# Will this change to a Trainium2 kernel pass its check?

The kernel runs 3 model parts in a row (gemma, jetmoe, whisper) on the 8 cores of one Trainium2 chip. It is written with Tile and Bass and kept as a source tree under src/, which a build step joins into one file. The check builds it, runs it in the instruction-level simulator with the race detector on, and compares the outputs with a reference. The source before the change passes.

## The change

~~~diff
--- a/src/whisper/config.py
+++ b/src/whisper/config.py
@@ -11,6 +11,7 @@
 EPS = 1e-5
 SCALE = 0.125
 NA, NB, TC = 60, 36, 48
+IN_FLIGHT = 5
 LATE_IN_FLIGHT = 5
 LAST = 3
 OFFSETS = dict(
--- a/src/whisper/loads.py
+++ b/src/whisper/loads.py
@@ -2,7 +2,7 @@
 from src.common.base import P, ts
 from src.common.ordering import look_back
 from src.common.stream import in_steps, row, runs, tiles_of, whole
-from src.whisper.config import CW, D, LAST, LATE_IN_FLIGHT, NC, NF, NK, NM, UP
+from src.whisper.config import CW, D, IN_FLIGHT, LAST, LATE_IN_FLIGHT, NC, NF, NK, NM, UP
 def vectors(k):
     k.space.lay(k, "first", rowsA=[2, D], b_qkv=[1, 3 * CW], b_ck=[1, 320])
     k.space.lay(k, "first", rowsB=[4, D], rowsO=[3, CW], b_cv=[1, 320], b_cq=[1, CW], b_up=[1, UP])
@@ -36,14 +36,14 @@
     w_cq = whole(k.w_cq, runs(ins["w_cq"], NK))
     k.stream.load("whisper_x", [*first, *w_qkv])
     k.stream.load("whisper_rows", rest)
-    k.next_loads = [mem[0], *halves(k.w_ck, wck), *mem[1:6], *w_o]
-    k.v_loads = [w_cq, *halves(k.w_cv, wcv)]
+    k.next_loads = [mem[0], *halves(k.w_ck, wck), mem[1], *w_o, *mem[2:5]]
+    k.v_loads = [mem[5], w_cq, *halves(k.w_cv, wcv)]
 def load_next(k):
     look_back(k.nc, [k.X0, k.ST0])
-    k.stream.load("whisper_next", k.next_loads)
+    k.stream.load("whisper_next", k.next_loads, flight=IN_FLIGHT)
 def load_v(k, behind):
     look_back(k.nc, behind)
-    k.stream.load("whisper_v", k.v_loads)
+    k.stream.load("whisper_v", k.v_loads, flight=IN_FLIGHT)
 def load_late(k, behind):
     ins = k.ins
     look_back(k.nc, behind)
--- a/src/whisper/order.py
+++ b/src/whisper/order.py
@@ -71,8 +71,6 @@
     self_transposes(k)
     others["turn1"]()
     k.background.settle()
-    others["send_shared"]()
-    others["send0"]()
     self_scores(k, 0)
     self_scores(k, 1)
     evacuate_v(k)
@@ -84,6 +82,7 @@
     run("K01")
     self_mix(k, (0, 1))
     gather_mixO(k)
+    others["send_shared"]()
     self_transposes_c(k)
     run("T10 T11")
     self_scores(k, 2)
@@ -93,14 +92,11 @@
     run("T21")
     self_mix(k, (2,))
     gather_mixC(k)
-    others["send1"]()
+    others["send0"]()
     others["turn2"]()
     others["turn_rest"]()
     k.background.settle()
-    others["send2"]()
-    others["send_rest"]()
     others["open_root"]()
-    others["done"]()
     more_constants(k)
 def self_output(k):
     run = k.background.run
@@ -111,10 +107,14 @@
     k.res1 = residual(k, k.xb, 4, 0, "res1")
     load_v(k, [k.MO, k.MC])
     o_projection(k, lambda: run("K40"), lambda: run("norms"))
+    k.others["send1"]()
+    k.others["send2"]()
+    k.others["send_rest"]()
     run("M2 T50 K41")
     swap_k(k, 0, 4)
     run("T51 v_bias K50 K51 M4")
     fold_cq(k)
+    k.others["done"]()
     load_late(k, [k.X1, k.ST1])
 def value(k, f):
     k.background.run("V%d0 V%d1" % (f, f))
~~~

## Review

The diff moves the calls send_shared, send0, send1, send2, send_rest and done to later points in src/whisper/order.py, and reorders loads in src/whisper/loads.py. This read of src/whisper/order.py asks where the first of those calls and load_next stand.

~~~text
$ cat -n src/whisper/order.py | sed -n '1,80p'
1	from functools import partial
2	from src.common.arena import Space
3	from src.common.exchange import Exchange
4	from src.common.matmul import keep_warm
5	from src.common.plan import KV_BANKS_BESIDE_SCORES, WHISPER, WHISPER_BANKS, WHISPER_EARLY
6	from src.common.program import Layer
7	from src.common.steps import Background, run
8	from src.whisper.config import OFFSETS
9	from src.whisper.cross_attn import (
10	    cross_mix, cross_norm, cross_out, cross_scores, cross_softmax, cross_spread, cross_transpose, gather_cmix,
11	)
12	from src.whisper.cross_kv import conflicts, kv_units, swap_k, swap_v
13	from src.whisper.cross_query import (
14	    cross_q, cross_q_products, cross_q_tiles, cross_qc_tile, fold_cq, spread_cq, swap_cq,
15	)
16	from src.whisper.fold import ROWS
17	from src.whisper.loads import load_input, load_late, load_next, load_v, own_gain
18	from src.whisper.mlp import exchange_partials, final_residual, fold_up, gather_output, mlp, reduce_columns
19	from src.whisper.plan import input_tiles, remote_tiles
20	from src.whisper.again import take_again
21	from src.whisper.project import co_projection, input_columns, o_projection, residual
22	from src.whisper.self_attn import (
23	    evacuate_qk, evacuate_v, fold_qkv, gather_mixC, gather_mixO, project_qkv, self_mix, self_mix_transpose, self_scores,
24	    self_softmax, self_transposes, self_transposes_c, spread_qkv, swap_c,
25	)
26	from src.whisper.vectors import constants, feature_columns, late_constants, more_constants, row_tables
27	class Whisper(Layer):
28	    offsets = OFFSETS
29	    def __init__(self, program):
30	        super().__init__(program, "whisper", Space(program.arena, "whisper", WHISPER, WHISPER_BANKS))
31	        self.early_tile = partial(Space(program.arena, "whisper", WHISPER_EARLY, {}).tile, "early")
32	        self.work_tile = partial(self.tile, "work")
33	        self.mark = {}
34	        self.oT = None
35	        self.drips = []
36	def drip(k, n=1):
37	    for _ in range(min(n, len(k.drips))):
38	        k.drips.pop(0)()
39	def begin(k):
40	    own_gain(k)
41	def load(k):
42	    load_input(k)
43	    k.remote = remote_tiles(k)
44	    k.background = Background(k, kv_units(k), conflicts)
45	def open_exchange(k):
46	    k.ex = Exchange(k.net, [tile[:] for tile in k.remote], sends=19, lanes=1, stream="whisper", tally=True)
47	def take_input(k, exchange, summands, announce):
48	    x = input_columns(k, exchange, summands, announce)
49	    run(x, 1)
50	    k.lnA, out = feature_columns(k, k.rowsA, k.early_tile, "lnA", "columns", ROWS)
51	    out()
52	    run(x)
53	    constants(k)
54	    keep_warm(k, 10, 2)
55	def project_input(k):
56	    k.nc.scalar.preload_act_table_set("natural_log_exp_and_others")
57	    load_next(k)
58	    k.others["cut2"]()
59	    project_qkv(k, 0)
60	    project_qkv(k, 1)
61	    for i in range(3):
62	        fold_qkv(k, i)
63	    k.fold_qkv.split()
64	    project_qkv(k, 2)
65	    spread_qkv(k)
66	def self_attention(k):
67	    run, others = k.background.run, k.others
68	    evacuate_qk(k)
69	    swap_c(k)
70	    others["turn0"]()
71	    self_transposes(k)
72	    others["turn1"]()
73	    k.background.settle()
74	    others["send_shared"]()
75	    others["send0"]()
76	    self_scores(k, 0)
77	    self_scores(k, 1)
78	    evacuate_v(k)
79	    run("T00 T01")
80	    self_softmax(k, 0)
~~~

Lines 74-75 hold send_shared and send0 after settle at 73; the lines past 80 are not yet shown. This read continues in src/whisper/order.py past the hunks of the diff and asks which calls stand between the old and new places, and which background units run before and after load_v at the o_projection hunk.

~~~text
$ cat -n src/whisper/order.py | sed -n '80,159p'
80	    self_softmax(k, 0)
81	    self_softmax(k, 1)
82	    run("k_bias K00")
83	    self_mix_transpose(k, (0, 1))
84	    run("K01")
85	    self_mix(k, (0, 1))
86	    gather_mixO(k)
87	    self_transposes_c(k)
88	    run("T10 T11")
89	    self_scores(k, 2)
90	    self_softmax(k, 2)
91	    run("T20 K10 K11")
92	    self_mix_transpose(k, (2,))
93	    run("T21")
94	    self_mix(k, (2,))
95	    gather_mixC(k)
96	    others["send1"]()
97	    others["turn2"]()
98	    others["turn_rest"]()
99	    k.background.settle()
100	    others["send2"]()
101	    others["send_rest"]()
102	    others["open_root"]()
103	    others["done"]()
104	    more_constants(k)
105	def self_output(k):
106	    run = k.background.run
107	    row_tables(k)
108	    late_constants(k)
109	    run("own M0 K20 K21 T30 T31 T40 K30 K31 T41")
110	    k.background.settle()
111	    k.res1 = residual(k, k.xb, 4, 0, "res1")
112	    load_v(k, [k.MO, k.MC])
113	    o_projection(k, lambda: run("K40"), lambda: run("norms"))
114	    run("M2 T50 K41")
115	    swap_k(k, 0, 4)
116	    run("T51 v_bias K50 K51 M4")
117	    fold_cq(k)
118	    load_late(k, [k.X1, k.ST1])
119	def value(k, f):
120	    k.background.run("V%d0 V%d1" % (f, f))
121	    k.background.settle()
122	    swap_v(k, f, f + 1)
123	def cross_attention(k):
124	    bg, run, others = k.background, k.background.run, k.others
125	    bg.settle()
126	    swap_k(k, 4, 6)
127	    cross_q_products(k)
128	    spread_cq(k)
129	    cross_q(k)
130	    swap_cq(k)
131	    others["add0"]()
132	    others["add1"]()
133	    cross_q_tiles(k)
134	    bg.settle()
135	    k.kv_banks[:] = KV_BANKS_BESIDE_SCORES
136	    k.res2 = residual(k, k.x1f, 5, 2, "res2", more=6)
137	    cross_scores(k, 0)
138	    run("V00")
139	    cross_qc_tile(k)
140	    cross_softmax(k, 0)
141	    run("V01 V10")
142	    cross_scores(k, 1)
143	    run("V11")
144	    bg.settle()
145	    swap_v(k, 0, 2)
146	    value(k, 2)
147	    cross_softmax(k, 1)
148	    k.nc.scalar.preload_act_table_set("gelu_apprx_tanh_and_others")
149	    value(k, 3)
150	    value(k, 4)
151	    cross_norm(k, 0)
152	    value(k, 5)
153	def cross_mixing(k):
154	    for g in range(2):
155	        for j in range(2):
156	            cross_transpose(k, j, g)
157	    keep_warm(k, 1, 6)
158	    cross_mix(k, [(g, f) for g in range(2) for f in range(4)] + [(0, 4), (1, 4)])
159	    cross_norm(k, 1)
~~~

Lines 96-118, taken with the diff, show that done moves from line 103 past swap_k, M4 and fold_cq to just before load_late, and load_v at 112 now precedes the last sends. Following the names in the diff, this grep asks where others, send_shared, turn_rest, open_root and done, the loads' flight argument, and the load lists are defined or used.

~~~text
$ grep -rnE 'others|send_shared|send_rest|open_root|"done"|turn_rest|flight|IN_FLIGHT|next_loads|v_loads|def look_back' src
src/jetmoe/config.py:41:BESIDE = dict(dmas=4, flight=6)
src/jetmoe/order.py:9:    collect_ahead, fill_table, make_spread, send_ahead, send_shared, sum_ahead, turn_rest,
src/jetmoe/order.py:111:    k.ex.announce(send_shared(k))
src/jetmoe/order.py:122:def open_root(k):
src/jetmoe/order.py:124:def others(k, background, bank):
src/jetmoe/order.py:126:    def send_rest():
src/jetmoe/order.py:132:    def send_shared_rows():
src/jetmoe/order.py:146:    steps["turn_rest"] = lambda: background.play([turn_rest(k, bank)])
src/jetmoe/order.py:147:    steps.update(send_rest=send_rest, send_shared=send_shared_rows, add_ahead=add_ahead, done=k.ex.settle)
src/jetmoe/order.py:148:    return dict(steps, open_root=lambda: open_root(k))
src/jetmoe/ahead.py:36:def turn_rest(k, bank):
src/jetmoe/ahead.py:62:def send_shared(k):
src/jetmoe/loads.py:9:    k.stream.load("shared", [([k.ws], slices[0] + slices[1])], flight=BESIDE["flight"])
src/whisper/config.py:14:LATE_IN_FLIGHT = 5
src/whisper/order.py:56:    k.nc.scalar.preload_act_table_set("natural_log_exp_and_others")
src/whisper/order.py:58:    k.others["cut2"]()
src/whisper/order.py:67:    run, others = k.background.run, k.others
src/whisper/order.py:70:    others["turn0"]()
src/whisper/order.py:72:    others["turn1"]()
src/whisper/order.py:74:    others["send_shared"]()
src/whisper/order.py:75:    others["send0"]()
src/whisper/order.py:96:    others["send1"]()
src/whisper/order.py:97:    others["turn2"]()
src/whisper/order.py:98:    others["turn_rest"]()
src/whisper/order.py:100:    others["send2"]()
src/whisper/order.py:101:    others["send_rest"]()
src/whisper/order.py:102:    others["open_root"]()
src/whisper/order.py:103:    others["done"]()
src/whisper/order.py:124:    bg, run, others = k.background, k.background.run, k.others
src/whisper/order.py:131:    others["add0"]()
src/whisper/order.py:132:    others["add1"]()
src/whisper/order.py:148:    k.nc.scalar.preload_act_table_set("gelu_apprx_tanh_and_others")
src/whisper/order.py:168:    warm, others = partial(keep_warm, k), k.others
src/whisper/order.py:171:        others[name]()
src/whisper/loads.py:5:from src.whisper.config import CW, D, LAST, LATE_IN_FLIGHT, NC, NF, NK, NM, UP
src/whisper/loads.py:39:    k.next_loads = [mem[0], *halves(k.w_ck, wck), *mem[1:6], *w_o]
src/whisper/loads.py:40:    k.v_loads = [w_cq, *halves(k.w_cv, wcv)]
src/whisper/loads.py:43:    k.stream.load("whisper_next", k.next_loads)
src/whisper/loads.py:46:    k.stream.load("whisper_v", k.v_loads)
src/whisper/loads.py:59:    k.stream.load("whisper_late", loads, flight=LATE_IN_FLIGHT)
(48 lines in all)
~~~

The grep shows that the moved steps are built in others(k, background, bank) of src/jetmoe/order.py, lines 124-148, and that done is k.ex.settle of that layer. This read asks what each step sends or settles, and what open_root does with the exchange.

~~~text
$ cat -n src/jetmoe/order.py | sed -n '85,164p'
85	def before_routed(k):
86	    shared_products(k, 0)
87	    hs = [shared_activate(k, 0)]
88	    shared_products(k, 1)
89	    slot_scales_prepare(k)
90	    slot_scales(k)
91	    hs.append(shared_activate(k, 1))
92	    evacuate_gathered(k, (ND - 1,))
93	    shared_products(k, 2)
94	    shared_turn(k, 0, hs[0])
95	    evacuate_gathered(k, range(0, 4))
96	    shared_turn(k, 1, hs[1])
97	    hs.append(shared_activate(k, 2))
98	    evacuate_gathered(k, range(4, BLOCKS_BEFORE))
99	    shared_products(k, 3)
100	    shared_turn(k, 2, hs[2])
101	def routed(k):
102	    p = k.pipe
103	    keep_own_rows(k)
104	    gate_section(k, p)
105	    sent = shared_gather_send(k)
106	    load_window_starts(k)
107	    up_start_section(k, p)
108	    for arrival in sent:
109	        k.ex.announce(arrival)
110	    up_section(k, p)
111	    k.ex.announce(send_shared(k))
112	    down_section(k, p)
113	def send_first(k):
114	    k.ahead_sent = [send_ahead(k, 0, lane=False)]
115	def fallback(k, then):
116	    with k.tc.If(k.overflows > 0, preferred_fallthrough_block=True, label="overflow"):
117	        then(*recompute_dense(k))
118	def handed(k, m, tokens):
119	    return turned_pairs(k, m, tokens)
120	def announce_ahead(k):
121	    k.ex.announce(k.ahead_sent[0])
122	def open_root(k):
123	    k.ex_root = Exchange(k.net, [k.y[:]], sends=N_GROUPS * (TB - 1) + 1, lanes=1, stream="root")
124	def others(k, background, bank):
125	    steps, rows = {}, {}
126	    def send_rest():
127	        background.settle()
128	        k.ahead_sent.append(send_ahead(k, 1, lane=True))
129	    def send(g):
130	        background.settle()
131	        rows[g] = send_rows(k, g)
132	    def send_shared_rows():
133	        rows["shared"] = shared_rows_exchange(k)
134	    def add(g):
135	        if g == 0:
136	            k.ex.announce(rows["shared"])
137	        k.ex.announce(rows[g])
138	        background.play(sum_rows(k, g, bank))
139	    def add_ahead():
140	        k.ex.announce(k.ahead_sent[1])
141	        background.play(sum_ahead(k, bank))
142	    for g in range(N_GROUPS):
143	        steps[f"turn{g}"] = lambda g=g: background.play(turn_rows(k, g, bank))
144	        steps[f"send{g}"], steps[f"add{g}"] = (lambda g=g: send(g)), (lambda g=g: add(g))
145	    steps["cut2"] = lambda: cut_last(k)
146	    steps["turn_rest"] = lambda: background.play([turn_rest(k, bank)])
147	    steps.update(send_rest=send_rest, send_shared=send_shared_rows, add_ahead=add_ahead, done=k.ex.settle)
148	    return dict(steps, open_root=lambda: open_root(k))
149	def collections(k):
150	    parts = [lambda g=g, b=b: collect(k, g, b) for g in range(N_GROUPS) for b in range(1, TB)]
151	    return [*parts, lambda: collect_ahead(k)]
152	def collected(k):
153	    k.ex_root.root_arrived([k.y[:]])
154	    look_back(k.nc, [k.y])
155	    return [lambda _, b=b: store(k, b) for b in range(TB)]
~~~

The grep shows that src/whisper/loads.py line 40 defines v_loads and line 46 loads them; the diff moves mem[5] there and mem[2:5] behind w_o. This read asks which tiles mem[i] fill, in which order, and what load_late does around them.

~~~text
$ cat -n src/whisper/loads.py | sed -n '1,62p'
1	import concourse.bass as bass
2	from src.common.base import P, ts
3	from src.common.ordering import look_back
4	from src.common.stream import in_steps, row, runs, tiles_of, whole
5	from src.whisper.config import CW, D, LAST, LATE_IN_FLIGHT, NC, NF, NK, NM, UP
6	def vectors(k):
7	    k.space.lay(k, "first", rowsA=[2, D], b_qkv=[1, 3 * CW], b_ck=[1, 320])
8	    k.space.lay(k, "first", rowsB=[4, D], rowsO=[3, CW], b_cv=[1, 320], b_cq=[1, CW], b_up=[1, UP])
9	    def rows(tile, names):
10	        return [tile], [(tile[n : n + 1], row(k.ins[s][:])) for n, s in enumerate(names.split())]
11	    qkv = [k.b_qkv], [(k.b_qkv[:, ts(n, CW)], row(k.ins["b_" + s][:])) for n, s in enumerate("qkv")]
12	    first = [rows(k.rowsA, "g_a b_a"), qkv]
13	    rest = [rows(k.b_ck, "b_ck"), rows(k.rowsB, "g_c b_c g_m b_m"), rows(k.rowsO, "b_o b_co b_down")]
14	    return first, [*rest, rows(k.b_cv, "b_cv"), rows(k.b_cq, "b_cq"), rows(k.b_up, "b_up")]
15	def own_gain(k):
16	    k.own_g = k.tile("gain", "own_g", [CW // 2, 2])
17	    mine = k.ins["g_a"][bass.ds(k.program.rank("scalar") * CW, CW)]
18	    k.stream.aside(k.nc.scalar, [(k.own_g[:], mine.rearrange("(q m) -> q m", m=2))])
19	def load_input(k):
20	    ins = k.ins
21	    heads, own = (2, [P, 5, 320]), [P, NK, CW]
22	    first, rest = vectors(k)
23	    k.space.lay(k, "first", w_qkv=(3, own), w_ck=heads, mem=(NF, [P, D]), w_oO=[P, NC, CW], w_oC=[P, 2, CW])
24	    k.space.lay(k, "first", w_cq=own, w_cv=heads)
25	    k.space.lay(k, "wide", w_coO=[P, NC, CW], w_coC=[64, 4, CW])
26	    memr = tiles_of(ins["mem"])
27	    wck, wcv = runs(ins["w_ck"], NK), runs(ins["w_cv"], NK)
28	    wo = ins["w_o"][:, :].rearrange("(i r) c -> r i c", r=320)
29	    mem = [whole(k.mem[f], memr[:, f]) for f in range(NF)]
30	    def halves(tiles, src):
31	        return [whole(t, src[:, 5 * n : 5 * n + 5]) for n, t in enumerate(tiles)]
32	    w_qkv = [whole(w, runs(ins["w_" + s], NK)) for w, s in zip(k.w_qkv, "qkv")]
33	    mid = ins["w_o"][:, :].rearrange("(i r) c -> i r c", r=320)[:, 128:192].rearrange("i (s q) c -> i s (q c)", q=2)
34	    w_o = [([k.w_oO], [(k.w_oO[:, 0::2], wo[0:128]), (k.w_oO[:, 1::2], wo[192:320])])]
35	    w_o += [([k.w_oC], [(k.w_oC[:].rearrange("p q c -> p (q c)"), mid)])]
36	    w_cq = whole(k.w_cq, runs(ins["w_cq"], NK))
37	    k.stream.load("whisper_x", [*first, *w_qkv])
38	    k.stream.load("whisper_rows", rest)
39	    k.next_loads = [mem[0], *halves(k.w_ck, wck), *mem[1:6], *w_o]
40	    k.v_loads = [w_cq, *halves(k.w_cv, wcv)]
41	def load_next(k):
42	    look_back(k.nc, [k.X0, k.ST0])
43	    k.stream.load("whisper_next", k.next_loads)
44	def load_v(k, behind):
45	    look_back(k.nc, behind)
46	    k.stream.load("whisper_v", k.v_loads)
47	def load_late(k, behind):
48	    ins = k.ins
49	    look_back(k.nc, behind)
50	    k.space.lay(k, "late", w_up=[P, NK, UP], w_down=(LAST, [P, D]))
51	    k.w_down += [k.tile("late2", f"w_down{m}", [P, D]) for m in range(LAST, NM)]
52	    wco = ins["w_co"][:, :].rearrange("(i r) c -> r i c", r=320)
53	    wup = runs(ins["w_up"], NK)
54	    wdown = ins["w_down"][:, :].rearrange("(p m) c -> p m c", m=NM)
55	    loads = [
56	        ([k.w_coO], [(k.w_coO[:, 0::2], wco[0:128]), (k.w_coO[:, 1::2], wco[192:320])]), whole(k.w_coC, wco[128:192]),
57	        in_steps(k.w_up, wup, 2), *(whole(w, wdown[:, m]) for m, w in enumerate(k.w_down)),
58	    ]
59	    k.stream.load("whisper_late", loads, flight=LATE_IN_FLIGHT)
~~~

The diff, taken with the loads.py lines, shows that mem[2:5] now follow w_oO and w_oC and mem[5] heads load_v; order.py of jetmoe shows that done is settle of its exchange. Open hazards: T units reading a late mem tile, queue blocking, the exchange's semaphores and lanes, and memory shared with the sends' sources. From kv_units, imported at order.py 12: what do T units use, and what conflicts?

~~~text
$ cat -n src/whisper/cross_kv.py | sed -n '1,80p'
1	from src.common.base import ALU, BF16, F32, P, ts
2	from src.common.evacuate import copy, shifted
3	from src.common.matmul import accumulate, turn
4	from src.common.plan import KV_BANKS
5	from src.whisper.config import HF, NF, NK
6	from src.whisper.vectors import vector_units
7	ON_ACT = (1, 2)
8	def conflicts(pending, name):
9	    return pending[0] == "T" and name[0] != "T" and pending[1] == name[1]
10	def kv_units(k):
11	    nc = k.nc
12	    k.space.lay(k, "memT", memT=[P, NK, HF])
13	    k.space.lay(k, "remote", kn=[P, 2 * HF], kco=[P, HF], vn=[P, NF, 320])
14	    k.space.lay(k, "remote", F32, b_ckf=[P, 3])
15	    k.kv_banks = list(KV_BANKS)
16	    def bank():
17	        k.kv_banks.append(k.kv_banks.pop(0))
18	        return k.kv_banks[-1]
19	    k.next_bank = bank
20	    def frames(f):
21	        return slice(128 * f, 128 * f + 128)
22	    def transpose(f, half):
23	        def unit():
24	            pt = k.bank("memT", [P, 5, 128], BF16, turn=half)
25	            blocks = [k.mem[f][:, 5 * half + a :: NK] for a in range(5)]
26	            k.last = turn(nc, [pt[:, a, :] for a in range(5)], blocks, k.const.ident)
27	            dst = k.memT[:, 5 * half : 5 * half + 5, frames(f)]
28	            return lambda: copy(nc, "scalar" if half or f in ON_ACT else "vector", dst, pt[:])
29	        return unit
30	    def k_heads(f, n):
31	        cell = {}
32	        dst, bias = k.kn[:, HF * n + 128 * f : HF * n + 128 * f + 128], k.b_ckf[:, n : n + 1]
33	        cols = slice(192 * n, 192 * n + 128)
34	        def multiply(half):
35	            pairs = [(k.w_ck[half][:, a, cols], k.memT[:, 5 * half + a, frames(f)]) for a in range(5)]
36	            k.last = accumulate(nc, cell["ps"][:], pairs, start=half == 0, stop=half == 1)
37	        def first():
38	            cell["ps"] = k.bank(bank(), [P, 128])
39	            multiply(0)
40	        def second():
41	            multiply(1)
42	            return lambda: shifted(nc, "scalar" if n or f in ON_ACT else "vector", dst, cell["ps"][:], bias)
43	        def whole():
44	            first()
45	            return second()
46	        return first, second, whole
47	    def k_middle(f):
48	        def unit():
49	            ps = k.bank(bank(), [P, 128])
50	            for a in range(NK):
51	                for b in range(2):
52	                    nc.tensor.matmul(
53	                        ps[ts(b, 64), :], lhsT=k.w_ck[a // 5][:, a % 5, 128:192], rhs=k.memT[:, a, frames(f + b)],
54	                        start=a == 0, stop=a == NK - 1,
55	                    )
56	            def out():
57	                for b in range(2):
58	                    shifted(nc, "scalar", k.kco[0:64, frames(f + b)], ps[ts(b, 64), :], k.b_ckf[ts(b, 64), 2:3])
59	            return out
60	        return unit
61	    def v_frames(f):
62	        cell = {}
63	        def multiply(half):
64	            pairs = [(k.memT[:, 5 * half + a, frames(f)], k.w_cv[half][:, a, :]) for a in range(5)]
65	            k.last = accumulate(nc, cell["ps"][:], pairs, start=half == 0, stop=half == 1)
66	        def first():
67	            cell["ps"] = k.bank(bank(), [P, 320])
68	            multiply(0)
69	        def second():
70	            ps = cell["ps"]
71	            multiply(1)
72	            return lambda: nc.vector.tensor_tensor(out=k.vn[:, f, :], in0=ps[:], in1=k.b_cvb[:], op=ALU.add)
73	        return [first, second]
74	    k_bias, norms, own, v_bias = vector_units(k, bank)
75	    units = dict(k_bias=k_bias, norms=norms, own=own, v_bias=v_bias)
76	    for f in range(NF):
77	        v = v_frames(f)
78	        for n in range(2):
79	            units[f"T{f}{n}"] = transpose(f, n)
80	            for part, unit in zip(("a", "b", ""), k_heads(f, n)):
~~~

The others() steps at src/jetmoe/order.py lines 124-148 call send_rows, shared_rows_exchange, send_ahead and settle, whose bodies have not been shown. This grep asks where they and the load, settle, announce and flight routines of the exchange and stream are defined, and who else calls them.

~~~text
$ grep -rnE 'def (send_rows|shared_rows_exchange|send_ahead|settle|load|announce|root_arrived|turn_rest|sum_ahead|sum_rows|turn_rows|cut_last|swap_k|fold_cq|swap_c|lay)\b|class (Stream|Exchange|Network|Net|Background)|\.settle\b|look_back\(|flight' src
src/jetmoe/down.py:67:def cut_last(k):
src/jetmoe/config.py:41:BESIDE = dict(dmas=4, flight=6)
src/jetmoe/shared.py:64:def shared_rows_exchange(k):
src/jetmoe/order.py:127:        background.settle()
src/jetmoe/order.py:130:        background.settle()
src/jetmoe/order.py:147:    steps.update(send_rest=send_rest, send_shared=send_shared_rows, add_ahead=add_ahead, done=k.ex.settle)
src/jetmoe/order.py:154:    look_back(k.nc, [k.y])
src/jetmoe/ahead.py:36:def turn_rest(k, bank):
src/jetmoe/ahead.py:44:def send_ahead(k, i, lane):
src/jetmoe/ahead.py:70:def sum_ahead(k, bank):
src/jetmoe/loads.py:9:    k.stream.load("shared", [([k.ws], slices[0] + slices[1])], flight=BESIDE["flight"])
src/jetmoe/combine.py:5:def turn_rows(k, g, bank):
src/jetmoe/combine.py:16:def send_rows(k, g):
src/jetmoe/combine.py:19:def sum_rows(k, g, bank):
src/whisper/cross_kv.py:86:def swap_k(k, lo, hi):
src/whisper/mlp.py:123:    look_back(nc, [*(tile for tile in k.remote if tile is not k.OUT), *loaded])
src/whisper/order.py:41:def load(k):
src/whisper/order.py:73:    k.background.settle()
src/whisper/order.py:99:    k.background.settle()
src/whisper/order.py:110:    k.background.settle()
src/whisper/order.py:121:    k.background.settle()
src/whisper/order.py:125:    bg.settle()
src/whisper/order.py:134:    bg.settle()
src/whisper/order.py:144:    bg.settle()
src/whisper/order.py:172:    k.background.settle()
src/whisper/order.py:181:    k.ex.settle()
src/whisper/self_attn.py:28:def swap_c(k):
src/whisper/cross_query.py:7:def fold_cq(k):
src/whisper/loads.py:42:    look_back(k.nc, [k.X0, k.ST0])
src/whisper/loads.py:45:    look_back(k.nc, behind)
src/whisper/loads.py:49:    look_back(k.nc, behind)
src/whisper/loads.py:59:    k.stream.load("whisper_late", loads, flight=LATE_IN_FLIGHT)
src/gemma/order.py:115:    k.ex.settle()
src/gemma/order.py:156:            k.ex_hid.settle()
src/gemma/order.py:157:            k.ex.settle()
src/gemma/order.py:175:    k.ex_hid.settle()
src/gemma/order.py:176:    k.ex_out.settle()
src/common/arena.py:40:    def lay(self, owner, region, dtype=BF16, **shapes):
src/common/stream.py:21:    def issue(self, queue, src, shape, dmas=1, flight=None):
src/common/stream.py:30:            if flight is not None and len(self.sent) >= flight:
(55 lines in all)
~~~

In cross_kv.py lines 22-29, T units read k.mem[f] and write one memT region per f and half; line 9 makes a pending T unit conflict with a non-T unit of the same f. Line 30 of src/common/stream.py, from the grep, tests the flight count. This read asks which engine and which semaphores the flight limit waits on.

~~~text
$ cat -n src/common/stream.py | sed -n '1,80p'
1	from src.common.base import P, product, ts
2	from src.common.ordering import start_after
3	SLOTS = 24
4	def whole(tile, src):
5	    return [tile], [(tile[:], src)]
6	def in_steps(tile, src, step):
7	    return [tile], [(tile[:, i : i + step], src[:, i : i + step]) for i in range(0, tile.shape[1], step)]
8	def row(ap):
9	    return ap.rearrange("(o n) -> o n", o=1)
10	def runs(ap, n):
11	    return ap.rearrange("(p k) c -> p k c", k=n)
12	def tiles_of(ap):
13	    return ap.rearrange("(n p) c -> p n c", p=128)
14	class Ring:
15	    def __init__(self, tc, slots):
16	        self.slots, self.issued = slots, 0
17	        self.fed = [tc.alloc_semaphore(f"fed{i}") for i in range(len(slots))]
18	        self.freed = tc.alloc_semaphore("freed")
19	        self.count = [0] * len(slots)
20	        self.landed, self.sent = [], []
21	    def issue(self, queue, src, shape, dmas=1, flight=None):
22	        i, n = self.issued, len(self.slots)
23	        self.issued += 1
24	        dst = self.slots[i % n][:, 0 : product(shape)]
25	        if len(shape) == 2:
26	            dst = dst.rearrange("p (a d) -> p a d", a=shape[0])
27	        if i >= n:
28	            queue.wait_ge(self.freed, i - n + 1)
29	        for part in range(dmas):
30	            if flight is not None and len(self.sent) >= flight:
31	                queue.wait_ge(*self.sent[-flight])
32	            at = ts(part, shape[0] // dmas)
33	            queue.dma_start(out=dst[:, at], in_=src[:, at]).then_inc(self.fed[i % n], 16)
34	            self.count[i % n] += 16
35	            self.sent.append((self.fed[i % n], self.count[i % n]))
36	        self.landed.append(self.sent[-1])
37	    def take(self, engine, i):
38	        engine.wait_ge(*self.landed[i])
39	        return self.slots[i % len(self.slots)]
40	    def next(self, n):
41	        return self.holding(self.issued, self.issued + n - 1)
42	    def holding(self, first, last):
43	        return [self.slots[i % len(self.slots)] for i in range(first, min(last + 1, first + len(self.slots)))]
44	class Reader:
45	    def __init__(self, ring, engine, signals, first, pieces, per_piece):
46	        self.ring, self.engine, self.signals, self.first = ring, engine, signals, first
47	        self.per_piece, self.left, self.taken = per_piece, [per_piece] * pieces, 0
48	    def block(self, n):
49	        piece, at = divmod(n, self.per_piece)
50	        while self.taken <= piece:
51	            self.ring.take(self.engine, self.first + self.taken)
52	            self.taken += 1
53	        slots = self.ring.slots
54	        return slots[(self.first + piece) % len(slots)][:, ts(at, P)]
55	    def used(self, n, instruction, *sems):
56	        piece = n // self.per_piece
57	        self.left[piece] -= 1
58	        self.signals.signal(instruction, *sems, *([] if self.left[piece] else [self.ring.freed]))
59	class Stream:
60	    def __init__(self, tc, sections):
61	        self.tc, self.nc, self.sections, self.turn = tc, tc.nc, sections, 0
62	    def load(self, name, loads, after=None, flight=SLOTS, **how):
63	        sync, landed = self.nc.sync, []
64	        with self.sections.counted(name, "load", SLOTS) as section:
65	            if after is not None:
66	                start_after(self.tc, section.marker, after)
67	            fed = [(ring, pieces) for ring, pieces in loads if isinstance(ring, Ring)]
68	            slots = fed and fed[0][0].next(sum(len(pieces) for _, pieces in fed))
69	            if slots:
70	                section.mark(sync.nop(), self._turn(), slots)
71	            for tiles, pieces in loads:
72	                for piece in pieces:
73	                    if isinstance(tiles, Ring):
74	                        tiles.issue(sync, *piece, **how)
75	                        continue
76	                    if len(landed) >= flight:
77	                        section.wait(sync, landed[-flight])
78	                    load = sync.dma_start(out=piece[0], in_=piece[1])
79	                    landed.append(section.mark(load, self._turn(), tiles, by=16))
80	    def _turn(self):
~~~

The Exchange class is imported at src/whisper/order.py 3 from src/common/exchange.py, and done is settle of jetmoe's exchange. This read asks how sends take lanes.

~~~text
$ cat -n src/common/exchange.py | sed -n '1,80p'
1	import concourse.bass as bass
2	from concourse.kernels.custom_comms import collective
3	from src.common.base import ALL, ALU, N_CORES
4	from src.common.peers import Peers
5	RING = 51
6	EVERY_ENGINE = 16
7	class Net:
8	    def __init__(self, tc):
9	        self.tc, self.nc, self.peers, self.opened = tc, tc.nc, Peers(tc), 0
10	    def block(self, buffers, slots, stream):
11	        n = slots if self.opened else RING
12	        self.opened += 1
13	        return self.tc.collective(replica_groups=ALL, shared_outs=list(buffers), sems=n, stream=stream)
14	class Exchange:
15	    def __init__(self, net, buffers, sends, lanes, stream=None, tally=False):
16	        self.tc, self.nc, self.peers = net.tc, net.nc, net.peers
17	        self.block = net.block(buffers, sends + lanes, stream)
18	        self.cc = self.block.__enter__()
19	        slots = list(self.cc.sems)[-(sends + lanes) :]
20	        self.arrivals, self.lanes, self.tally = slots[:sends], slots[sends:], tally
21	        self.unread = []
22	        self.to_root = []
23	        self.at_root = []
24	    def _lane(self, wanted=True):
25	        if not wanted:
26	            return None
27	        lane = self.lanes.pop(0)
28	        self.lanes.append(lane)
29	        while not self.tally and any(u[0] is lane for u in self.unread):
30	            self._settle_oldest()
31	        return lane
32	    def _close(self):
33	        if self.block is not None:
34	            self.block.__exit__(None, None, None)
35	            self.block = None
36	    def _sent(self, lane, count, sources):
37	        self._close()
38	        if lane is not None:
39	            self.unread.append((lane, count, sources))
40	    @property
41	    def last_send(self):
42	        return self.cc.last_trigger
43	    def everyone(self, dst, src, announce=True, lane=True, **pattern):
44	        arrived, lane = self.arrivals.pop(0), self._lane(lane)
45	        how = {} if lane is None else {"local_sem": lane}
46	        inc = self.cc.remote_dma_broadcast_einops(dst, src, remote_sem=arrived, **how, **pattern)
47	        self._sent(lane, self.nc.gpsimd.remote_dma_broadcast_local_sem_inc, [src])
48	        if announce:
49	            self.announce((arrived, inc, [dst]))
50	        return arrived, inc, [dst]
51	    def scatter(self, dst, src, pattern, **how):
52	        return self.everyone(dst, src, rearrange=pattern, **how)
53	    def gather(self, dst, src, lane=True):
54	        free = " ".join("abcd"[: len(src.shape) - 1])
55	        return self.everyone(dst, src, lane=lane, repeat=f"R p {free} -> S p R {free}")
56	    def announce(self, arrival):
57	        sem, inc, buffers = arrival
58	        self.cc.wait_inc(sem, inc, acquire=buffers)
59	    def _transfer(self, to, mask, pieces, arrived):
60	        pieces = [([src], [bass.Dst(dst, rid=to.rid, pnc=to.pnc, write_sem=arrived.sem)]) for dst, src in pieces]
61	        return bass.RemoteDMATransfer(dma_engine_mask=mask, pieces=pieces, alu_op=bass.HOSTGEN_ALU_COPY)
62	    def pair(self, moves):
63	        arrived, lane = self.arrivals.pop(0), self._lane()
64	        share = EVERY_ENGINE // len(moves(0))
65	        for arm, rank in self.peers.arms():
66	            transfers = []
67	            for n, (flip, pieces) in enumerate(moves(rank % 2)):
68	                to, mask = self.peers.reach(arm, rank ^ flip)
69	                mine = sum(1 << e for e in range(n * share, (n + 1) * share))
70	                assert mask & mine == mine, (arm.logical, mask)
71	                transfers.append(self._transfer(to, mine, pieces, arrived))
72	            self.cc.remote_dma_fused(transfers, local_sem=lane)
73	        every = [piece for parity in range(2) for _, pieces in moves(parity) for piece in pieces]
74	        self._sent(lane, EVERY_ENGINE, [src for _, src in every])
75	        self.announce((arrived, EVERY_ENGINE, [dst for dst, _ in every]))
76	    def route(self, moves, engines, buffers, lane=True):
77	        arrived, lane = self.arrivals.pop(0), self._lane(lane)
78	        how = {} if lane is None else {"local_sem": lane}
79	        for arm, rank in self.peers.arms():
80	            free, transfers = (1 << EVERY_ENGINE) - 1, []
~~~

The stream.py read shows that load issues every DMA on nc.sync and that the flight wait is on earlier landings; exchange.py lines 38-39 show that a send with a lane enters its sources in unread. From others(), which tiles do jetmoe's sends use?

~~~text
$ grep -rnE '(jetmoe/.*(space\.lay|k\.tile\(|k\.ex\.|self\.ex|lanes=|OFFSETS|rows=|Space\())|(jetmoe/(combine|ahead):?.*)|jetmoe.*(def send|def shared_rows|return k\.ex)|k\.ex\.(scatter|everyone|route|pair|to_root|gather)|^(WHISPER|JETMOE|[A-Z_]+) = (dict|\{)|lanes=[0-9]' src
src/main.py:6:SPECS = {"gemma": spec_gemma, "jetmoe": spec_jetmoe, "whisper": spec_whisper}
src/jetmoe/config.py:41:BESIDE = dict(dmas=4, flight=6)
src/jetmoe/shared.py:47:        sent.append(k.ex.everyone(k.hs_all[:, js, :], src, announce=False, lane=False, **how))
src/jetmoe/shared.py:66:    return k.ex.scatter(sx, k.s_send[:, 1:TB, :], "R (S i) b f -> S (i b) R f", announce=False)
src/jetmoe/order.py:84:    k.ex = Exchange(k.net, remote, sends=2 + 2 + len(k.ahead_recv) + N_GROUPS + len(more), lanes=4)
src/jetmoe/order.py:123:    k.ex_root = Exchange(k.net, [k.y[:]], sends=N_GROUPS * (TB - 1) + 1, lanes=1, stream="root")
src/jetmoe/ahead.py:45:    return k.ex.scatter(
src/jetmoe/ahead.py:57:SPLIT_ENGINES = {
src/jetmoe/ahead.py:65:    return k.ex.route(moves, SPLIT_ENGINES, [k.s_ahead[:]], lane=False)
src/jetmoe/combine.py:18:    return k.ex.scatter(k.y_recv[g][:], k.y_send[g][:], pattern, announce=False)
src/whisper/cross_attn.py:89:    k.ex.gather(k.CO[:], k.cmixO[:])
src/whisper/cross_attn.py:90:    k.ex.gather(k.CM[:], k.cmixC[:])
src/whisper/cross_kv.py:93:    k.ex.pair(moves)
src/whisper/cross_kv.py:101:    k.ex.pair(moves)
src/whisper/config.py:16:OFFSETS = dict(
src/whisper/mlp.py:105:    k.ex.scatter(k.Y3[:], parts, "R (S s) f -> S (R s) f", sizes=dict(s=16))
src/whisper/order.py:46:    k.ex = Exchange(k.net, [tile[:] for tile in k.remote], sends=19, lanes=1, stream="whisper", tally=True)
src/whisper/self_attn.py:32:    k.ex.pair(moves)
src/whisper/self_attn.py:78:    k.ex.gather(k.MO[:], k.mixO[:])
src/whisper/self_attn.py:80:    k.ex.everyone(k.MC[:], k.mixC[:], repeat="R (s q) t -> S (R s) q t", sizes=dict(s=16, q=2))
src/whisper/cross_query.py:24:    k.ex.pair(moves)
src/gemma/order.py:28:    k.ex = Exchange(k.net, [tile[:] for tile in early], sends=24, lanes=6, stream="early")
src/gemma/order.py:117:    k.ex_hid = Exchange(k.net, [tile[:] for tile in (*k.hid.values(), k.rows["z"])], sends=16, lanes=7, stream="hid")
src/gemma/order.py:147:    k.ex_out = Exchange(k.net, [tile[:] for tile in (*k.y_all, k.zg_all)], sends=5, lanes=5, stream="out")
src/gemma/attention.py:41:    k.ex.gather(k.mixT[t][:], k.mix[t][:])
src/gemma/qkv.py:36:    k.ex.pair(lambda parity: [(flip, [(slots[parity], mine)]) for flip in (1, 0)])
src/gemma/oproj.py:24:    k.ex.gather(k.h_main[t][:].rearrange("p (R j) q -> p R j q", j=2), a[:])
src/gemma/oproj.py:26:    k.ex.everyone(k.h_rest[t][:], b[:], repeat="R i j q -> S (R i) j q")
src/common/base.py:13:BYTES = {BF16: 2, F32: 4, I32: 4}
src/common/plan.py:3:GEMMA = {
src/common/plan.py:17:JETMOE = {
src/common/plan.py:31:DENSE = {"w": (0, 24576), "hid": (121856, 5120), "x": (65728, 16384)}
src/common/plan.py:33:WHISPER = {
src/common/plan.py:44:WHISPER_EARLY = {"early": (110592, 16384)}
src/common/plan.py:45:GEMMA_BANKS = {
src/common/plan.py:56:WHISPER_BANKS = {
src/build.py:155:LOADED = {}
~~~

The grep lists the exchange calls, such as the scatter of k.y_send at jetmoe/combine.py 18 and of k.s_send at jetmoe/shared.py 66, but not the bytes of the tiles. It points to src/common/plan.py, lines 17, 33, 44 and 56, for the regions and banks. Which whisper regions of w_o, mem, memT and remote lie over jetmoe's regions?

~~~text
$ cat -n src/common/plan.py | sed -n '1,72p'
1	from src.common.arena import check_apart
2	CONST = (210688, 1568)
3	GEMMA = {
4	    "h2": (0, 18432),
5	    "hid0": (18432, 18432),
6	    "hid1": (36864, 18432),
7	    "hid2": (55296, 18432),
8	    "hid3": (73728, 18432),
9	    "wo": (92160, 9216),
10	    "wr": (101376, 9216),
11	    "w0": (110592, 24576),
12	    "w1": (135168, 24576),
13	    "w2": (159744, 24576),
14	    "keep": (184320, 26368),
15	}
16	GEMMA_Y = (162176, 18432)
17	JETMOE = {
18	    "ring": (0, 90112),
19	    "hs_all": (90112, 11264),
20	    "mine1": (105472, 1024),
21	    "mine0": (159744, 1536),
22	    "xT": (110592, 16384),
23	    "recv": (126976, 8192),
24	    "rows": (135168, 8064),
25	    "ws": (143232, 11264),
26	    "early": (154496, 5248),
27	    "x": (162176, 18432),
28	    "late": (180608, 3712),
29	    "keep": (184320, 23808),
30	}
31	DENSE = {"w": (0, 24576), "hid": (121856, 5120), "x": (65728, 16384)}
32	WHISPER_LOADED = [(32768, 32960), (86208, 3904)]
33	WHISPER = {
34	    "remote": (0, 32768),
35	    "first": (32768, 57344),
36	    "memT": (90112, 15360),
37	    "late": (106496, 20480),
38	    "late2": (135168, 8064),
39	    "wide": (143232, 15744),
40	    "work": (180608, 22080),
41	    "x": (208128, 2560),
42	    "gain": (212256, 32),
43	}
44	WHISPER_EARLY = {"early": (110592, 16384)}
45	GEMMA_BANKS = {
46	    "xT": (0, 1, 6), "rot": 7, "k": 2, "v": 3, "q": (4, 5),
47	    "scores": 6, "turned": 1, "mix": 7,
48	    "gain": (2, 3), "y": (2, 3), "row_y": 1, "row_x": 1, "sum_y": 0, "sum_x": 6, "x1T": 0, "r2": 6,
49	    "w_gate": (4, 2), "w_up": (5, 3),
50	    "w_gate_piped": (0, 2, 4), "w_up_piped": (1, 3, 5),
51	    "y2": (6, 5), "row_z": (0, 0, 0, 1), "sum_z": (7, 2, 7, 0),
52	}
53	DOWN_BANKS = ((0, 3), (3, 3), (6, 3), (9, 1), (10, 3), (13, 3))
54	CUT_BANKS = ({"vector": 0, "scalar": 1}, {"vector": 2, "scalar": 3}, {"vector": 4, "scalar": 5})
55	AHEAD_BANKS = ((6, "vector"), (7, "scalar"))
56	WHISPER_BANKS = {
57	    "columns": 0, "qkv_rows": 1, "qkv_gb": (0, 1), "x_own": 6,
58	    "qk": 6, "v": 7, "qk_turned": 5, "qkc_turned": 7,
59	    "self_scores": (6, 5, 7), "self_P": 6, "self_mix": 5,
60	    "project": (5, 6), "gram": 7,
61	    "memT": (0, 1),
62	    "cq_rows": 0, "cq_gb": 5, "cq": 7, "cq_turned": 7, "cqc": 5,
63	    "scores": (0, 3), "P": (0, 1, 3, 4), "norm": 0, "mix": 2, "mix_c": 5,
64	    "up_gb": 4, "x2_turned": 7, "up": (0, 1, 2, 3, 4), "ln3": 6, "down": (7, 5, 0), "reduce": 4,
65	}
66	KV_BANKS = [2, 3, 4]
67	KV_BANKS_BESIDE_SCORES = [6, 7]
68	check_apart([JETMOE[r] for r in ("ws", "early", "late")], [GEMMA[r] for r in ("hid0", "h2", "wo")])
69	check_apart([WHISPER["x"], *WHISPER_LOADED], DENSE.values())
70	check_apart([JETMOE[r] for r in ("mine0", "mine1")], [*DENSE.values(), *(WHISPER[r] for r in WHISPER)])
71	check_apart([JETMOE[r] for r in ("x", "ws", "rows", "keep", "recv", "early", "hs_all")], DENSE.values())
72	check_apart([JETMOE["x"]], [WHISPER[r] for r in WHISPER])
~~~

From plan.py: first (32768-90112) and remote avoid rows and keep; work (180608-202688) crosses late and keep, late2 equals rows, and wide crosses ws and early. Hazards open: work tiles over delayed send sources. Which regions hold y_send, s_send and the ahead sources, and which offsets do whisper's work tiles take?

~~~text
$ grep -rnE '(y_send|s_send|ahead_send|y_recv) ?=|y_send\[|s_send|ahead_send|\("(rows|keep|late|early|x)", |k, "(rows|keep|late|early|x)"|OFFSETS|^    "?[a-z_A-Z0-9]+"?[=:] ?(dict\(|\{|[0-9])|[a-zA-Z_0-9"]+[=:] ?\(?[0-9]{3,6}\)?, "?[a-zA-Z_0-9]+"?[=:] ?\(?[0-9]' src
src/jetmoe/dispatch.py:8:        k.ssq = k.tile("early", "ssq", [P, TB], F32)
src/jetmoe/dispatch.py:12:        k.mean_square, k.rstd = (k.tile("keep", n, [P, TB], F32) for n in ("mean_square", "rstd"))
src/jetmoe/dispatch.py:38:    hi = k.tile("keep", "rs_hi", [P, TB])
src/jetmoe/dispatch.py:39:    lo = k.tile("keep", "rs_lo", [P, TB])
src/jetmoe/dispatch.py:41:    k.rs_wide = k.tile("late", "rs_wide", [P, 2, TB, P])
src/jetmoe/dispatch.py:47:    k.slot_rstd = k.tile("keep", "slot_rstd", [P, CAP], F32)
src/jetmoe/down.py:57:        dst = k.ahead_send[0][:, first * P : (first + n) * P]
src/jetmoe/down.py:75:    done[p.ahead, len(AHEAD_BANKS)] = [k.ahead_send[0], *(k.ps[b] for b, _ in AHEAD_BANKS)]
src/jetmoe/owners.py:9:        half = k.tile("early", f"{name}_{n}", [prod.shape[0], rows, n // 2], F32)
src/jetmoe/owners.py:15:    three = k.tile("early", "three", [P, 3, E], F32)
src/jetmoe/owners.py:18:    sums = k.tile("early", "sums", [P, 3], F32)
src/jetmoe/owners.py:20:    k.pairs = k.tile("early", "mine_total", [P, 2])
src/jetmoe/owners.py:22:    k.own_before = k.tile("early", "own_before", [P, OWN])
src/jetmoe/owners.py:26:    k.starts = k.tile("keep", "starts", [1, E + 1], I32)
src/jetmoe/owners.py:42:    k.mask_own = k.tile("keep", "mask_own", [OWN, E])
src/jetmoe/owners.py:45:    k.own_pos = k.tile("keep", "own_pos", [OWN, 2, E], F32)
src/jetmoe/owners.py:50:    ext = k.tile("keep", "ext", [OWN, E], F32)
src/jetmoe/owners.py:52:    loc = k.tile("keep", "loc", [OWN, E], F32)
src/jetmoe/owners.py:54:    r1 = k.tile("keep", "r1", [OWN, E], F32)
src/jetmoe/owners.py:56:    weight = k.tile("keep", "weight", [OWN, E], F32)
src/jetmoe/owners.py:58:    k.q = k.tile("keep", "q", [OWN, 2, E, 16])
src/jetmoe/owners.py:66:    k.weigh = k.tile("keep", "weigh", [P, 2, OWN])
src/jetmoe/fallback.py:16:    k.groups = k.tile("keep", "groups", [P, 2, n])
src/jetmoe/fallback.py:23:    k.limit = k.tile("keep", "limit", [n, 1], F32)
src/jetmoe/fallback.py:29:    over = k.tile("keep", "over", [n, E + 1], F32)
src/jetmoe/fallback.py:32:    k.over = k.tile("keep", "over16", [n, 1])
src/jetmoe/fallback.py:38:    k.flag = k.tile("keep", "flag", [1, 1], I32)
src/jetmoe/fallback.py:45:        self.x, self.h, self.junk = (tile("x", n, [P, D]) for n in ("x", "h", "junk"))
src/jetmoe/fallback.py:46:        self.act = tile("x", "act", [P, 2 * P], F32)
src/jetmoe/fallback.py:47:        self.hid = tile("x", "hid", [P, P])
src/jetmoe/fallback.py:130:        dve.tensor_tensor(columns, columns, k.s_send[:, b, :], ALU.add)
src/jetmoe/fallback.py:152:    for nothing in (k.s_ahead, k.s_send, k.weigh, k.weigh_ahead):
src/jetmoe/route.py:10:    k.space.lay(k, "early", lower=[P, P], before=[P, E + 1])
src/jetmoe/route.py:17:    index = k.tile("early", "index", [P, CAP], I32)
src/jetmoe/route.py:19:    k.iota1 = k.tile("early", "iota1", [P, CAP], F32)
src/jetmoe/route.py:21:    k.space.lay(k, "early", F32, peak=[P, 2 * E - 1], is_mine=[P, E])
src/jetmoe/route.py:27:    k.routed_to = k.tile("early", "mask", [P, TB, E], F32)
src/jetmoe/route.py:29:    run = k.earlier = k.tile("early", "run", [P, TB, E], F32)
src/jetmoe/route.py:34:    k.first, k.total = (k.tile("early", n, [P, E]) for n in ("first", "total"))
src/jetmoe/route.py:37:    k.gT = k.tile("early", "gT", [P, ND], F32)
(104 lines in all)
~~~

The last grep did not show the regions of y_send, s_send or the ahead sources, nor whisper's work offsets, so that hazard stays open. The order of loads against T units is closed on printed lines. The question now is what the check reports for the changed kernel.

## Verdict

1. The change limits whisper_next and whisper_v to 5 DMAs in flight, moves w_o ahead of mem[2:5], moves mem[5] to load_v, and delays jetmoe's sends and done.
2. Unwritten mem: T units read k.mem[f] (cross_kv.py 22-29). T00 to T41 run at order.py 79-109, after load_next at 57 has issued mem[0:5]. T50 and T51 run at 114 and 116, after load_v at 112. Each load is issued before its reader, so this is closed.
3. Blocking: the flight wait (stream.py 76-77) is on an earlier landing on sync. load_v looks back at MO and MC, gathered at order.py 86 and 95, ahead of the PE's T50. No cycle is seen; the body of look_back was not read.
4. Bytes of the loads: first is 32768-90112, memT 90112-105472 and remote 0-32768; none crosses rows, recv or keep (plan.py 17-43). late2 equals rows and wide crosses ws and early, but their loads come in load_late, and done still precedes it.
5. Lanes: jetmoe's exchange has 4, and the order among its sends is kept, so the settling in _lane keeps its order.
6. Still open: work (180608-202688) crosses late and keep. The regions of the send sources and work's offsets were not shown. A clash would likely give a deadlock or a race; this weighs most, but likely the sources lie in rows or the offsets avoid them. Passing is likelier.

Forecast: passes.

## The check

~~~text
tile_stack_gemma_jetmoe_whisper.py: 53 modules, 3399 lines
Relative error of output 0 in the simulator: 7.891e-03
Relative error of output 1 in the simulator: 8.938e-03
Relative error of output 2 in the simulator: 9.927e-03
1 passed
~~~

## What the pass rests on

The check passed, with relative errors from 7.891e-03 to 9.927e-03, so the changed kernel is sound in the run; the region of y_send was not shown. The place of load_v before T50, for mem[5], is the candidate. How does the library treat a read of bytes last written through another tensor, or never written?

~~~text
$ grep -rnE 'potentially conflicting|uninitialized|[Uu]nwritten|before (it is|being) written|never written' lib/concourse
(library or docs, not printed)
~~~

By the diff, load_v carries mem[5]; by cross_kv.py line 25, T50 reads it. This grep asks where the mem tiles, w_cq and w_cv are used in src, so that moving load_v past T50 touches no earlier reader than T50.

~~~text
$ grep -rnE 'k\.mem\b|w_cq\b|w_cv\b|v_loads|load_v\(' src
src/whisper/cross_kv.py:25:            blocks = [k.mem[f][:, 5 * half + a :: NK] for a in range(5)]
src/whisper/cross_kv.py:64:            pairs = [(k.memT[:, 5 * half + a, frames(f)], k.w_cv[half][:, a, :]) for a in range(5)]
src/whisper/config.py:24:        **cut("w_q w_k w_v w_o w_cq w_co w_up", None, EIGHT),
src/whisper/config.py:26:        **cut("w_ck w_cv", None, PAIRS),
src/whisper/mlp.py:121:    loaded = [*k.w_qkv, *k.mem, *k.w_ck, *k.w_cv, k.w_cq, k.w_oO, k.w_oC, k.rowsA, k.b_qkv, k.b_ck, k.rowsB, k.rowsO]
src/whisper/order.py:108:    load_v(k, [k.MO, k.MC])
src/whisper/cross_query.py:8:    k.fold_cq = Fold(k, "cq", k.work_tile, [k.w_cq], k.b_cq)
src/whisper/cross_query.py:15:    k.mark["cq"] = accumulate(k.nc, k.cq_ps[:], [(k.X1[:, a, :], k.w_cq[:, a, :]) for a in range(NK)])
src/whisper/loads.py:24:    k.space.lay(k, "first", w_cq=own, w_cv=heads)
src/whisper/loads.py:27:    wck, wcv = runs(ins["w_ck"], NK), runs(ins["w_cv"], NK)
src/whisper/loads.py:29:    mem = [whole(k.mem[f], memr[:, f]) for f in range(NF)]
src/whisper/loads.py:36:    w_cq = whole(k.w_cq, runs(ins["w_cq"], NK))
src/whisper/loads.py:40:    k.v_loads = [mem[5], w_cq, *halves(k.w_cv, wcv)]
src/whisper/loads.py:44:def load_v(k, behind):
src/whisper/loads.py:46:    k.stream.load("whisper_v", k.v_loads, flight=IN_FLIGHT)
~~~

The grep for the exchange and stream routines named src/common/arena.py line 40 as lay, which places the mem tiles. This read asks whether a tile laid there starts with a writer's claim over the old bytes.

~~~text
$ cat -n src/common/arena.py | sed -n '1,75p'
1	from src.common.base import BF16, BYTES, F32, product
2	SBUF_BYTES = 212992
3	N_BANKS = 8
4	BANK_BYTES = 2048
5	def rounded(n, to=32):
6	    return (n + to - 1) // to * to
7	def overlap(a, b):
8	    return a[0] < b[0] + b[1] and b[0] < a[0] + a[1]
9	def check_apart(one, other):
10	    shared = [(a, b) for a in one for b in other if overlap(a, b)]
11	    assert not shared, shared
12	class Arena:
13	    def __init__(self, sbuf, psum):
14	        self.sbuf, self.psum, self.count = sbuf, psum, 0
15	    def place(self, name, shape, dtype, at):
16	        size = product(shape[1:]) * BYTES[dtype]
17	        assert 0 <= at and at + size <= SBUF_BYTES and at % 32 == 0, (name, at, size)
18	        return self.sbuf.tile(list(shape), dtype, name=name, offset=at)
19	    def bank(self, name, shape, dtype, bank):
20	        size = product(shape[1:]) * BYTES[dtype]
21	        assert bank * BANK_BYTES + size <= N_BANKS * BANK_BYTES, (name, bank, size)
22	        self.count += 1
23	        return self.psum.tile(list(shape), dtype, name=f"{name}_{self.count}", offset=bank * BANK_BYTES)
24	class Space:
25	    def __init__(self, arena, layer, regions, banks):
26	        self.arena, self.layer, self.regions, self.banks = arena, layer, regions, banks
27	        ranges = sorted(regions.values())
28	        for n, one in enumerate(ranges):
29	            check_apart([one], ranges[n + 1 :])
30	        assert sum(ranges[-1]) <= SBUF_BYTES, (layer, ranges[-1])
31	        self.used = dict.fromkeys(regions, 0)
32	    def tile(self, region, name, shape, dtype=BF16, at=None):
33	        first, size = self.regions[region]
34	        need = rounded(product(shape[1:]) * BYTES[dtype])
35	        if at is None:
36	            at = self.used[region]
37	            self.used[region] += need
38	        assert at + need <= size, (self.layer, region, name, at, need, size)
39	        return self.arena.place(f"{self.layer}_{name}", shape, dtype, first + at)
40	    def lay(self, owner, region, dtype=BF16, **shapes):
41	        for name, shape in shapes.items():
42	            if isinstance(shape, tuple):
43	                tiles = [self.tile(region, f"{name}{i}", shape[1], dtype) for i in range(shape[0])]
44	            else:
45	                tiles = self.tile(region, name, shape, dtype)
46	            setattr(owner, name, tiles)
47	    def free(self, *regions):
48	        for region in regions:
49	            self.used[region] = 0
50	    def bank(self, role, shape, dtype=F32, turn=0):
51	        banks = role if isinstance(role, int) else self.banks[role]
52	        if not isinstance(banks, int):
53	            banks = banks[turn % len(banks)]
54	        return self.arena.bank(f"{self.layer}_{role}", shape, dtype, banks)
~~~

The src grep shows k.mem read at cross_kv.py 25 and mem[5] loaded in v_loads at loads.py 40; arena.py places the tile without writing it, and the stub of ShadowMemory (lib/concourse/bass_interp_rust.pyi) says that, where check_uninitialized_reads is on, as it is by default, a read that meets bytes never written or written last through a different tensor raises. Does the kernel fail when load_v comes after the units T50 and T51?

Since mem[5] moved from load_next to load_v, the safety of T50 and T51 rests on load_v standing ahead of them in self_output, so that the transposes follow the DMA that fills mem[5]. With load_v moved behind the line that runs T51, K50, K51 and M4, the transposes of frame 5 precede its write in program order. They should read bytes that the ring of jetmoe likely left at that place in region first, and the check of reads should refuse them.

~~~diff
--- a/src/whisper/order.py
+++ b/src/whisper/order.py
@@ -105,7 +105,6 @@
     run("own M0 K20 K21 T30 T31 T40 K30 K31 T41")
     k.background.settle()
     k.res1 = residual(k, k.xb, 4, 0, "res1")
-    load_v(k, [k.MO, k.MC])
     o_projection(k, lambda: run("K40"), lambda: run("norms"))
     k.others["send1"]()
     k.others["send2"]()
@@ -113,6 +112,7 @@
     run("M2 T50 K41")
     swap_k(k, 0, 4)
     run("T51 v_bias K50 K51 M4")
+    load_v(k, [k.MO, k.MC])
     fold_cq(k)
     k.others["done"]()
     load_late(k, [k.X1, k.ST1])
~~~

A bad read is likely: a PE transpose of T50 reads mem[5] before its load, and the simulator should report bytes that are uninitialized or potentially conflicting with another tensor's.

~~~text
tile_stack_gemma_jetmoe_whisper.py: 53 modules, 3399 lines
Relative error of output 0 in the simulator: 7.891e-03
Relative error of output 1 in the simulator: 8.938e-03
Relative error of output 2 in the simulator: 4.098e-02
E   AssertionError: relative error 4.097728e-02 > 2e-2 in output 2
E   assert 0.04097728494746292 < 0.02
1 failed
~~~

## Why

In the passing version, load_v in self_output (src/whisper/order.py) issues the DMA for mem[5] on nc.sync before T50 and T51, whose transposes read k.mem[5] (src/whisper/cross_kv.py, line 25). With load_v moved behind both, output 2 failed at 4.098e-02 against a limit of 2e-2, while outputs 0 and 1 kept their errors. The patch moved the loads of w_cq and w_cv too, but left them ahead of fold_cq and the V units, which use them. No run isolates the flight limit or the delayed sends.

The try's forecast slipped in expecting a read error: the run reported none and ended with wrong values in output 2.

In these runs the kernel held where the load of mem[5] came before T50 and T51 in program order, and output 2 failed where it came after them.

Read before the verdict: src/whisper/order.py:1-80, src/whisper/order.py:80-159, src/jetmoe/order.py:85-164, src/whisper/loads.py:1-62, src/whisper/cross_kv.py:1-80, src/common/stream.py:1-80, src/common/exchange.py:1-80, src/common/plan.py:1-72.
